# Will this change to a Trainium2 kernel pass its check?

The kernel runs 3 model parts in a row (gemma, jetmoe, whisper) on the 8 cores of one Trainium2 chip. It is written with Tile and Bass and kept as a source tree under src/, which a build step joins into one file. The check builds it, runs it in the instruction-level simulator with the race detector on, and compares the outputs with a reference. The source before the change passes.

## The change

~~~diff
--- a/src/common/plan.py
+++ b/src/common/plan.py
@@ -132,7 +132,7 @@
         "self_pT": 6,
         "self_mix": 5,
         "memT": (0, 1),
-        "kv_beside_sums": (4, 1),
+        "kv_beside_sums": (1, 4),
         "kv": (2, 3, 4),
         "kv_last": (6, 7),
         "columns": (5, 6),
--- a/src/whisper/order.py
+++ b/src/whisper/order.py
@@ -28,16 +28,15 @@
 def first_keys(k, banks):
     k.kv_banks, k.psum = "kv_beside_sums", borrowed(banks)
     k.bg = Background(k, kv_units(k), reads)
-    k.bg.run("T00 T01 k_bias K00 T10 T11 K01 K10 K11")
+    k.bg.run("T00 T01 k_bias T11 T10")
     k.bg.settle()
     k.psum = k.map.bank
 def first_norm(k, meanwhile):
     ln1_normalize(k)
-    k.bg.run("T20 T21")
+    k.bg.run("K00 K01 T20 T21")
     k.bg.settle()
-    k.warm(2, 4)
     ln1_transpose(k)
-    k.bg.run("K20 K21")
+    k.bg.run("K10 K11")
     k.bg.settle()
     out = residual_columns(k)
     project_qkv(k, 0)
@@ -54,35 +53,34 @@
     self_scores(k, 0)
     self_scores(k, 1)
     evacuate_v(k)
-    run("T30 T31 M0")
-    k.warm(1, 0)
+    run("K20 K21 T30")
+    k.warm(1, 1)
     self_softmax(k, 0)
     self_softmax(k, 1)
     self_mix_transpose(k, (0, 1))
-    k.warm(1, 0)
+    k.warm(1, 1)
     self_mix_o(k)
     gather_mix_o(k)
-    run("K30")
+    run("M0")
     self_transposes_c(k)
+    run("T31")
+    self_scores(k, 2)
     run("T40")
-    self_scores(k, 2)
-    run("T41")
     self_softmax(k, 2)
-    run("K31 T50")
+    run("K30 T41")
     self_mix_transpose(k, (2,))
     k.warm(1, 4)
     self_mix_c(k)
     gather_mix_c(k)
     row_tables(k)
     clear_middle_head(k)
-    run("T51 M2 K40")
-    k.bg.settle()
-    swap_k(k, 0, 4)
+    run("K31 T50 K40")
 def first_residual(k):
     run = k.bg.run
-    run("own K41")
+    run("own M2 T51")
+    swap_k(k, 0, 4)
     k.res1 = residual(k, "residual", k.xb, 4, 0, "res1")
-    o_projection(k, lambda: run("K50"), lambda: run("K51"))
+    o_projection(k, lambda: run("K41 K50"), lambda: run("K51"))
 def queries(k):
     bg = k.bg
     bg.run("norms M4 v_bias")
@@ -106,13 +104,13 @@
     swap_v(k, f, f + 1)
 def scores(k):
     cross_scores(k, 0)
-    cross_qc_tile(k)
     cross_softmax(k, 0)
     value(k, 2)
+    value(k, 3)
+    cross_qc_tile(k)
     cross_scores(k, 1)
     cross_softmax(k, 1)
     k.nc.scalar.preload_act_table_set("gelu_apprx_tanh_and_others")
-    value(k, 3)
     value(k, 4, load=False)
     cross_norm(k, 0)
     value(k, 5, load=False)
~~~

## Review

The change alters the bank order of kv_beside_sums in src/common/plan.py and moves background units and attention steps in src/whisper/order.py. Which steps does src/whisper/order.py run, in what order, before and around the moved lines?

~~~text
$ cat -n src/whisper/order.py | sed -n '1,80p'
1	from src.common.order import Background, look_back
2	from src.common.spread import feature_columns
3	from src.common.types import P
4	from src.whisper.columns import co_projection, o_projection, residual
5	from src.whisper.config import NK
6	from src.whisper.cross_attn import (
7	    cross_mix, cross_norm, cross_out, cross_q, cross_q_tiles, cross_qc_tile, cross_scores, cross_softmax,
8	    cross_spread, cross_transpose, fold_cq, spread_cq, swap_cq,
9	)
10	from src.whisper.cross_kv import borrowed, kv_units, reads, swap_k, swap_v
11	from src.whisper.layer_norm import ln1_normalize, ln1_transpose
12	from src.whisper.loads import late_loads
13	from src.whisper.mlp import (
14	    down, exchange_partials, final_residual, fold_up, gather_output, mlp, reduce_columns, store,
15	)
16	from src.whisper.prologue import clear_middle_head, constants, core_registers, qkv_bias, residual_columns, row_tables
17	from src.whisper.self_attn import (
18	    evacuate_qk, evacuate_v, gather_mix_c, gather_mix_o, project_qkv, self_mix_c, self_mix_o, self_mix_transpose,
19	    self_scores, self_softmax, self_transposes, self_transposes_c, swap_c,
20	)
21	def before_x(k):
22	    k.nc.scalar.preload_act_table_set("natural_log_exp_and_others")
23	    constants(k)
24	    core_registers(k)
25	def spread_vectors(k):
26	    feature_columns(k, k.rowsA, k.lnA, k.map.bank("ln_rows", [P, NK, 2]))()
27	    qkv_bias(k)
28	def first_keys(k, banks):
29	    k.kv_banks, k.psum = "kv_beside_sums", borrowed(banks)
30	    k.bg = Background(k, kv_units(k), reads)
31	    k.bg.run("T00 T01 k_bias K00 T10 T11 K01 K10 K11")
32	    k.bg.settle()
33	    k.psum = k.map.bank
34	def first_norm(k, meanwhile):
35	    ln1_normalize(k)
36	    k.bg.run("T20 T21")
37	    k.bg.settle()
38	    k.warm(2, 4)
39	    ln1_transpose(k)
40	    k.bg.run("K20 K21")
41	    k.bg.settle()
42	    out = residual_columns(k)
43	    project_qkv(k, 0)
44	    project_qkv(k, 1)
45	    out()
46	    evacuate_qk(k)
47	    swap_c(k)
48	    project_qkv(k, 2)
49	    meanwhile()
50	    k.kv_banks = "kv"
51	def self_attention(k):
52	    run, k.bg.loads = k.bg.run, late_loads(k)
53	    self_transposes(k)
54	    self_scores(k, 0)
55	    self_scores(k, 1)
56	    evacuate_v(k)
57	    run("T30 T31 M0")
58	    k.warm(1, 0)
59	    self_softmax(k, 0)
60	    self_softmax(k, 1)
61	    self_mix_transpose(k, (0, 1))
62	    k.warm(1, 0)
63	    self_mix_o(k)
64	    gather_mix_o(k)
65	    run("K30")
66	    self_transposes_c(k)
67	    run("T40")
68	    self_scores(k, 2)
69	    run("T41")
70	    self_softmax(k, 2)
71	    run("K31 T50")
72	    self_mix_transpose(k, (2,))
73	    k.warm(1, 4)
74	    self_mix_c(k)
75	    gather_mix_c(k)
76	    row_tables(k)
77	    clear_middle_head(k)
78	    run("T51 M2 K40")
79	    k.bg.settle()
80	    swap_k(k, 0, 4)
~~~

The last lines show first_keys, first_norm and self_attention, with k.kv_banks switching to kv at line 50 after the units of first_norm. How do the remaining steps, from first_residual to the end of the file, follow, and which of them use the moved units?

~~~text
$ cat -n src/whisper/order.py | sed -n '80,159p'
80	    swap_k(k, 0, 4)
81	def first_residual(k):
82	    run = k.bg.run
83	    run("own K41")
84	    k.res1 = residual(k, "residual", k.xb, 4, 0, "res1")
85	    o_projection(k, lambda: run("K50"), lambda: run("K51"))
86	def queries(k):
87	    bg = k.bg
88	    bg.run("norms M4 v_bias")
89	    bg.settle()
90	    swap_k(k, 4, 6)
91	    fold_cq(k)
92	    bg.run("V00 V01")
93	    spread_cq(k)
94	    bg.run("V10")
95	    cross_q(k)
96	    bg.run("V11", load=False)
97	    swap_cq(k)
98	    cross_q_tiles(k)
99	    bg.settle()
100	    swap_v(k, 0, 2)
101	    k.kv_banks = "kv_last"
102	    k.res2 = residual(k, "residual2", k.x1f, 5, 2, "res2", more=6)
103	def value(k, f, load=True):
104	    k.bg.run("V%d0 V%d1" % (f, f), load=load)
105	    k.bg.settle()
106	    swap_v(k, f, f + 1)
107	def scores(k):
108	    cross_scores(k, 0)
109	    cross_qc_tile(k)
110	    cross_softmax(k, 0)
111	    value(k, 2)
112	    cross_scores(k, 1)
113	    cross_softmax(k, 1)
114	    k.nc.scalar.preload_act_table_set("gelu_apprx_tanh_and_others")
115	    value(k, 3)
116	    value(k, 4, load=False)
117	    cross_norm(k, 0)
118	    value(k, 5, load=False)
119	def mix(k):
120	    for j, g in ((0, 0), (1, 0), (0, 1), (1, 1)):
121	        cross_transpose(k, j, g)
122	    k.warm(1, 6)
123	    cross_mix(k, [(g, f) for g in range(2) for f in range(4)] + [(0, 4), (1, 4)], first=True)
124	    cross_norm(k, 1)
125	    cross_spread(k)
126	    k.warm(1, 6)
127	    cross_mix(k, [(0, 5), (1, 5)], last=True)
128	    cross_out(k)
129	def second_residual(k):
130	    k.warm(6, 6)
131	    fold_up(k, (0, 1, 2))
132	    co_projection(k, lambda: k.warm(2, 3))
133	    fold_up(k, (3, 4))
134	    k.stream.behind(k.bg.loads, k.sums_sent)
135	    final_residual(k)
136	    k.warm(4, 6)
137	def mlp_half(k):
138	    mlp(k)
139	    down(k)
140	    exchange_partials(k)
141	    k.ex.settle()
142	    k.warm(6, 5)
143	    reduce_columns(k)
144	    gather_output(k)
145	    look_back(k.nc, [k.x_landing, *k.w_qkv, *k.w_ck, *k.mem[:4], k.w_oO, k.w_oC, k.rowsB, k.rowsO, k.b_up])
146	    look_back(k.nc, [*k.landing, k.hid, k.y3])
147	    store(k)
~~~

The order file shows that the units come from kv_units and run through Background, which also takes reads; both functions are imported from src/whisper/cross_kv.py. Which banks, tiles and copies does each T, K and M unit use there?

~~~text
$ cat -n src/whisper/cross_kv.py | sed -n '1,80p'
1	from itertools import count
2	from src.common.matmul import accumulate, affine, copy, turn
3	from src.common.types import ACT, ALU, BF16, DVE, F32, P, ts
4	from src.whisper.config import HF, NF, NK
5	from src.whisper.prologue import vector_units
6	def borrowed(tiles):
7	    def place(what, shape, dtype, turn):
8	        bank, (p, *dims) = tiles[turn % len(tiles)][:], shape
9	        bank = bank if dtype == F32 else bank.bitcast(dtype)
10	        if len(dims) == 1:
11	            return bank[0:p, 0 : dims[0]]
12	        return bank[0:p, 0 : dims[0] * dims[1]].rearrange("p (a c) -> p a c", a=dims[0])
13	    return place
14	def transpose(k, f, half):
15	    def unit():
16	        pt = k.psum("memT", [P, 5, P], BF16, half)
17	        k.last = turn(k.nc, k.const.ident, [(pt[:, a, :], k.mem[f][:, 5 * half + a :: NK]) for a in range(5)])
18	        dst = k.memT[:, 5 * half : 5 * half + 5, ts(f, P)]
19	        return lambda: copy(k.nc, (DVE, ACT)[half], dst, pt[:])
20	    return unit
21	def k_heads(k, f, n, bank):
22	    cell = {}
23	    dst, bias = k.kn[:, HF * n + 128 * f : HF * n + 128 * f + 128], k.b_ckf[:, n : n + 1]
24	    cols = slice(192 * n, 192 * n + 128)
25	    def multiply(half):
26	        pairs = [(k.w_ck[half][:, a, cols], k.memT[:, 5 * half + a, ts(f, P)]) for a in range(5)]
27	        k.last = accumulate(k.nc, cell["ps"][:], pairs, first=half == 0, last=half == 1)
28	    def first():
29	        cell["ps"] = bank([P, P])
30	        multiply(0)
31	    def second():
32	        multiply(1)
33	        ps = cell["ps"]
34	        if n == 0:
35	            return lambda: k.nc.vector.tensor_scalar(out=dst, in0=ps[:], scalar1=bias, scalar2=None, op0=ALU.add)
36	        return lambda: affine(k.nc, ACT, dst, ps[:], 1.0, bias)
37	    def whole():
38	        first()
39	        return second()
40	    return first, second, whole
41	def k_middle(k, f, bank):
42	    def unit():
43	        ps = bank([P, P])
44	        for a in range(NK):
45	            for b in range(2):
46	                k.nc.tensor.matmul(
47	                    ps[64 * b : 64 * b + 64, :], lhsT=k.w_ck[a // 5][:, a % 5, 128:192],
48	                    rhs=k.memT[:, a, ts(f + b, P)], start=a == 0, stop=a == NK - 1,
49	                )
50	        def out():
51	            for b in range(2):
52	                half = slice(64 * b, 64 * b + 64)
53	                affine(k.nc, ACT, k.kco[0:64, ts(f + b, P)], ps[half, :], 1.0, k.b_ckf[half, 2:3])
54	        return out
55	    return unit
56	def v_frames(k, f, bank):
57	    cell = {}
58	    def pairs(half):
59	        return [(k.memT[:, 5 * half + a, ts(f, P)], k.w_cv[half][:, a, :]) for a in range(5)]
60	    def first():
61	        cell["ps"] = bank([P, 320])
62	        k.last = accumulate(k.nc, cell["ps"][:], pairs(0), last=False)
63	    def second():
64	        ps = cell["ps"]
65	        k.last = accumulate(k.nc, ps[:], pairs(1), first=False)
66	        return lambda: k.nc.vector.tensor_tensor(out=k.vn[:, f, :], in0=ps[:], in1=k.b_cvb[:], op=ALU.add)
67	    return first, second
68	def reads(name, pending):
69	    return pending[0] == "T" and name[0] != "T" and pending[1] == name[1]
70	def kv_units(k):
71	    turns = count()
72	    def bank(shape):
73	        return k.psum(k.kv_banks, shape, F32, next(turns))
74	    units = vector_units(k, bank)
75	    for f in range(NF):
76	        v = v_frames(k, f, bank)
77	        for n in range(2):
78	            units[f"T{f}{n}"] = transpose(k, f, n)
79	            for part, unit in zip(("a", "b", ""), k_heads(k, f, n, bank)):
80	                units[f"K{f}{n}{part}"] = unit
~~~

Lines 71 to 80 of src/whisper/cross_kv.py show one shared turn counter across the kv banks, and line 69 is true for a non-T unit named while a T unit of the same frame digit is pending. How do the end of kv_units, swap_k and swap_v read?

~~~text
$ cat -n src/whisper/cross_kv.py | sed -n '80,130p'
80	                units[f"K{f}{n}{part}"] = unit
81	            units[f"V{f}{n}"] = v[n]
82	        if f % 2 == 0:
83	            units[f"M{f}"] = k_middle(k, f, bank)
84	    return units
85	def swap_k(k, lo, hi):
86	    at = slice(128 * lo, 128 * hi)
87	    def moves(par):
88	        other = (1 - par) * HF
89	        return [
90	            (1, [(k.kx[:, at], k.kn[:, other + 128 * lo : other + 128 * hi]), (k.kcr[0:64, at], k.kco[0:64, at])])
91	        ]
92	    k.ex.swap(moves).wait()
93	def swap_v(k, lo, hi):
94	    tiles = range(lo, hi)
95	    def moves(par):
96	        own, other = (0, 192) if par == 0 else (192, 0)
97	        to_sibling = [(k.vr[:, f, 0:128], k.vn[:, f, other : other + 128]) for f in tiles]
98	        to_sibling += [(k.vr[:, f, 128:192], k.vn[:, f, 128:192]) for f in tiles]
99	        return [(1, to_sibling), (0, [(k.vo[:, f, :], k.vn[:, f, own : own + 128]) for f in tiles])]
100	    k.ex.swap(moves).wait()
~~~

The T units copy on DVE for half 0 and ACT for half 1, at line 19 of src/whisper/cross_kv.py, through a returned lambda. When does Background in src/common/order.py run that lambda, and what does settle do?

~~~text
$ cat -n src/common/order.py | sed -n '1,80p'
1	from concourse import mybir
2	from src.common.types import P
3	def run(steps, count=None):
4	    while count is None or count > 0:
5	        try:
6	            next(steps)
7	        except StopIteration:
8	            return
9	        if count is not None:
10	            count -= 1
11	def start_after(tc, what, earlier, reason="keep bulk loads out of the exchange's way"):
12	    data = mybir.DependencyInfo(mybir.DependencyClass.Sync, mybir.DependencyReason.DATA)
13	    tc.add_manual_dep(what, earlier.ins.name, data, reason=reason)
14	def ignore(tc, later, earlier, reason):
15	    for one in earlier:
16	        tc.declare_no_dep(later.ins, one.ins, reason=reason)
17	def look_back(nc, tiles):
18	    nc.sync.keepalive_nop([nc.sync.lower_ap(tile[:]) for tile in tiles])
19	WIDTH = 512
20	def make_zeros(k, region):
21	    zeros = k.map.tile(region, "zeros", [P, WIDTH])
22	    k.nc.vector.memset(zeros[:], 0.0)
23	    return zeros
24	class Warm:
25	    def __init__(self, k, zeros, place=None):
26	        self.k, self.zeros = k, zeros
27	        self.place = place or (lambda bank: k.map.bank(bank, [P, WIDTH]))
28	    def __call__(self, count, bank):
29	        out, zeros = self.place(bank), self.zeros
30	        for _ in range(count):
31	            self.k.nc.tensor.matmul(out[:], zeros[:, 0:P], zeros[:], start=True, stop=True)
32	class Background:
33	    def __init__(self, k, units, needs):
34	        self.k, self.units, self.needs = k, units, needs
35	        self.evacuate, self.pending = None, ""
36	        self.loads = []
37	    def run(self, names, load=True):
38	        for name in names.split():
39	            assert not self.pending or not self.needs(name, self.pending), (name, self.pending)
40	            after = self.units.pop(name)()
41	            self.settle()
42	            self.evacuate, self.pending = after, name
43	            if self.loads and load:
44	                self.k.stream.behind([self.loads.pop(0)], self.k.last)
45	    def settle(self):
46	        if self.evacuate:
47	            self.evacuate()
48	        self.evacuate, self.pending = None, ""
~~~

The change swaps the pair of kv_beside_sums in src/common/plan.py; the turn that a unit draws from the counter decides its bank among the kv banks, while a T unit takes its memT bank by its half. Which banks do all other PSUM names take in that table?

~~~text
$ cat -n src/common/plan.py | sed -n '100,175p'
100	        "x1T": 0,
101	        "r2": 6,
102	        "w_gate": (4, 2),
103	        "w_up": (5, 3),
104	        "w_gate_section": (0, 2, 4),
105	        "w_up_section": (1, 3, 5),
106	        "y2": (6, 7),
107	    },
108	    "jetmoe": {
109	        "route": 5,
110	        "weigh": 4,
111	        "all": tuple(range(N_BANKS)),
112	        "x_turned": (6, 0),
113	        "shared": (0, 0, 6, 0),
114	        "shared_turned": (6, 7),
115	        "shared_rows": (6, 7),
116	        "gathered": (1, 2, 3, 4, 5, 7),
117	        "dense": (1, 2, 3, 6),
118	        "cut": ({"vector": 0, "scalar": 1}, {"vector": 2, "scalar": 3}, {"vector": 4}, {"scalar": 5}),
119	        "turned": ((6, 7), (6, 7), (6, 7), (6, 7)),
120	        "sums": ({"vector": 0, "scalar": 1}, {"vector": 2, "scalar": 3}, {"vector": 2}, {"scalar": 3}),
121	    },
122	    "whisper": {
123	        "ln_rows": 5,
124	        "b_qkv": 4,
125	        "hT": (7, 5),
126	        "x_own": 4,
127	        "qk": 6,
128	        "v": 7,
129	        "qkT": 5,
130	        "qkcT": 7,
131	        "self_scores": (6, 5, 7),
132	        "self_pT": 6,
133	        "self_mix": 5,
134	        "memT": (0, 1),
135	        "kv_beside_sums": (4, 1),
136	        "kv": (2, 3, 4),
137	        "kv_last": (6, 7),
138	        "columns": (5, 6),
139	        "gram": 7,
140	        "cq_rows": 0,
141	        "cq_gb": 5,
142	        "cq": 7,
143	        "cqT": 7,
144	        "cqcT": 5,
145	        "cross_scores": (0, 3),
146	        "cross_pT": (0, 1, 3, 4),
147	        "norm": 0,
148	        "cross_mix": (2, 5),
149	        "upgb": 4,
150	        "x2T": 7,
151	        "up": (0, 1, 2, 3, 4),
152	        "spread3": 6,
153	        "down": (7, 5, 0),
154	        "reduce": 4,
155	    },
156	}
~~~

The order file uses k.bg, k.warm and settle at many steps and sets k.psum and kv_banks. Where in src/ are these names set and used, and where are first_keys, first_norm and self_attention called?

~~~text
$ grep -rnE 'def warm|kv_banks|k\.psum|first_keys|first_norm|self_attention\(|first_residual|def settle|def bank|k\.warm =|\.last\b' src
src/jetmoe/order.py:27:    k.warm = Warm(k, make_zeros(k, "zeros"), lambda bank: k.bank[bank])
src/jetmoe/order.py:112:def settle(k):
src/whisper/cross_attn.py:13:    k.last = accumulate(nc, rows[:], pairs + [(k.second[:], k.b_cq[:])])
src/whisper/cross_kv.py:16:        pt = k.psum("memT", [P, 5, P], BF16, half)
src/whisper/cross_kv.py:17:        k.last = turn(k.nc, k.const.ident, [(pt[:, a, :], k.mem[f][:, 5 * half + a :: NK]) for a in range(5)])
src/whisper/cross_kv.py:27:        k.last = accumulate(k.nc, cell["ps"][:], pairs, first=half == 0, last=half == 1)
src/whisper/cross_kv.py:62:        k.last = accumulate(k.nc, cell["ps"][:], pairs(0), last=False)
src/whisper/cross_kv.py:65:        k.last = accumulate(k.nc, ps[:], pairs(1), first=False)
src/whisper/cross_kv.py:72:    def bank(shape):
src/whisper/cross_kv.py:73:        return k.psum(k.kv_banks, shape, F32, next(turns))
src/whisper/order.py:28:def first_keys(k, banks):
src/whisper/order.py:29:    k.kv_banks, k.psum = "kv_beside_sums", borrowed(banks)
src/whisper/order.py:33:    k.psum = k.map.bank
src/whisper/order.py:34:def first_norm(k, meanwhile):
src/whisper/order.py:50:    k.kv_banks = "kv"
src/whisper/order.py:51:def self_attention(k):
src/whisper/order.py:81:def first_residual(k):
src/whisper/order.py:101:    k.kv_banks = "kv_last"
src/schedule.py:21:    before_x, first_keys, first_norm, first_residual, mix, mlp_half as whisper_mlp, queries, scores, second_residual,
src/schedule.py:98:    first_keys(w, [j.bank[b] for b in j.map.banks("turned")[0]])
src/schedule.py:111:    first_norm(w, lambda: last_sums(j))
src/schedule.py:114:    self_attention(w)
src/schedule.py:115:    first_residual(w)
src/gemma/order_attention.py:22:    k.warm = Warm(k, make_zeros(k, "w2"))
src/common/arena.py:33:    def bank(self, layer, bank, shape, dtype, name):
src/common/arena.py:47:    def banks(self, what):
src/common/arena.py:49:    def bank(self, what, shape, dtype=F32, turn=0):
src/common/order.py:44:                self.k.stream.behind([self.loads.pop(0)], self.k.last)
src/common/order.py:45:    def settle(self):
src/common/exchange.py:97:    def settle_root(self):
src/common/exchange.py:110:    def settle(self):
~~~

The table gives memT banks 0 and 1, the diff turns kv_beside_sums from 4 then 1 into 1 then 4, and Background emits an evacuation in settle, which run calls after the next unit's matmuls and which the order file also calls directly. How do bank and banks in src/common/arena.py place tiles?

~~~text
$ cat -n src/common/arena.py | sed -n '1,80p'
1	from src.common.plan import BANKS, BANK_BYTES, N_BANKS, PLAN, SBUF_BYTES
2	from src.common.types import BF16, F32, I32
3	_BYTES = {BF16: 2, F32: 4, I32: 4}
4	_ALIGN = 32
5	def bytes_of(shape, dtype):
6	    size = _BYTES[dtype]
7	    for n in shape[1:]:
8	        size *= n
9	    return -(-size // _ALIGN) * _ALIGN
10	class Arena:
11	    def __init__(self, sbuf, psum):
12	        self.sbuf, self.psum = sbuf, psum
13	        self.claims = {}
14	        self.names = set()
15	        self.bank_tiles = 0
16	    def claim(self, layer, region):
17	        key = layer, region
18	        if key not in self.claims:
19	            start, size = PLAN[layer][region]
20	            assert start % _ALIGN == 0 and start + size <= SBUF_BYTES, key
21	            for other, (lo, hi, _) in self.claims.items():
22	                assert start + size <= lo or hi <= start, f"{key} lies on {other}, which is not free"
23	            self.claims[key] = [start, start + size, 0]
24	        return self.claims[key]
25	    def tile(self, layer, region, name, shape, dtype):
26	        claim, size = self.claim(layer, region), bytes_of(shape, dtype)
27	        start, end, used = claim
28	        assert start + used + size <= end, f"{layer} {region}: no room for {name}, {used} + {size} of {end - start}"
29	        assert (layer, name) not in self.names, f"two tiles of {layer} are named {name}"
30	        self.names.add((layer, name))
31	        claim[2] += size
32	        return self.sbuf.tile(list(shape), dtype, name=f"{layer}_{name}", offset=start + used)
33	    def bank(self, layer, bank, shape, dtype, name):
34	        assert 0 <= bank and bank + -(-bytes_of(shape, dtype) // BANK_BYTES) <= N_BANKS
35	        self.bank_tiles += 1
36	        return self.psum.tile(list(shape), dtype, name=f"{layer}_{name}_{self.bank_tiles}", offset=bank * BANK_BYTES)
37	class Space:
38	    def __init__(self, arena, layer):
39	        self.arena, self.layer = arena, layer
40	    def tile(self, region, name, shape, dtype=BF16):
41	        return self.arena.tile(self.layer, region, name, shape, dtype)
42	    def tiles(self, region, specs):
43	        return {name: self.tile(region, name, *spec) for name, *spec in specs}
44	    def free(self, *regions):
45	        for region in regions:
46	            del self.arena.claims[self.layer, region]
47	    def banks(self, what):
48	        return BANKS[self.layer][what]
49	    def bank(self, what, shape, dtype=F32, turn=0):
50	        bank = BANKS[self.layer].get(what, what)
51	        bank = bank[turn % len(bank)] if isinstance(bank, tuple) else bank
52	        return self.arena.bank(self.layer, bank, shape, dtype, what)
~~~

The grep shows first_keys at line 98 with the borrowed turned banks 6 and 7, and first_norm at line 111 of src/schedule.py with last_sums of the jetmoe layer. Which jetmoe steps stand between them, and what else runs around?

~~~text
$ cat -n src/schedule.py | sed -n '60,135p'
60	    load_flag(j)
61	    place_last_bank(j)
62	    turn_half(j, 1, 1)
63	    shared_tile(j, 0)
64	    gather(j, 2)
65	    turn_half(j, 2, 0)
66	    shared_tile(j, 1)
67	    turn_half(j, 2, 1)
68	    end_gemma(g)
69	def jetmoe(g, j, w):
70	    store_gemma(g, range(NT - 1))
71	    look_back(g.nc, [g.out_all[NT - 1]])
72	    add_slots(j, RING)
73	    load_ring(j, EARLY, RING)
74	    store_gemma(g, [NT - 1])
75	    last_tiles(j)
76	    g.map.free("rows")
77	    j.map.free("hidden")
78	    fall_back(j)
79	    j.map.free("keep", "temp")
80	    place_x(w)
81	    gate_projection(j, w.x_landing)
82	    load_ring(j, RING, URGENT)
83	    up_projection(j)
84	def jetmoe_to_whisper(j, w):
85	    def hand_on(k, i):
86	        cols = batch_columns(i)
87	        n = min(cols.stop, D_WHISPER) - cols.start
88	        if n > 0:
89	            to_everyone(k.ex, w.x_landing, slice(cols.start, cols.start + n), k.near[i][0:OWN:TB, 0, 0:n])
90	    rows(j)
91	    place_first(w)
92	    place_keys(w)
93	    load_keys(w)
94	    load_ring(j, URGENT, None)
95	    load_first(w)
96	    w.warm = Warm(w, j.warm.zeros)
97	    before_x(w)
98	    first_keys(w, [j.bank[b] for b in j.map.banks("turned")[0]])
99	    for i in range(LAST):
100	        sum_batch(j, i)
101	        hand_on(j, i)
102	    handed_on = j.last_sum
103	    last_rows(j)
104	    spread_vectors(w)
105	    place_middle(w)
106	    load_second(w, handed_on)
107	    open_exchange(w)
108	    collect_first(j)
109	def whisper(j, w):
110	    place_small(w)
111	    first_norm(w, lambda: last_sums(j))
112	    end(j)
113	    place_late(w)
114	    self_attention(w)
115	    first_residual(w)
116	    store(j, 0)
117	    queries(w)
118	    settle(j)
119	    scores(w)
120	    store(j, 1)
121	    store(j, 2)
122	    mix(w)
123	    second_residual(w)
124	    whisper_mlp(w)
125	def run_program(g, j, w):
126	    gemma(g, j)
127	    gemma_to_jetmoe(g, j)
128	    jetmoe(g, j, w)
129	    jetmoe_to_whisper(j, w)
130	    whisper(j, w)
~~~

The unit table of kv_units starts from vector_units in src/whisper/prologue.py, which holds k_bias, own, norms and v_bias. How many kv bank turns does each take?

~~~text
$ cat -n src/whisper/prologue.py | sed -n '1,80p'
1	import concourse.bass as bass
2	from src.common.constants import select
3	from src.common.matmul import copy, product, turn
4	from src.common.registers import by_core
5	from src.common.spread import feature_columns, gather_columns, spread_row
6	from src.common.types import ACT, ALU, AX, BF16, DVE, P, PE
7	from src.whisper.config import CW, EPS, HF, MASKED, NA, NB, NK, T, TC
8	def core_registers(k):
9	    values = dict(
10	        o_at=lambda r: 32 * (r % 2), c_at=lambda r: 128 - 128 * (r % 2), col0=lambda r: CW * r,
11	        k_at=lambda r: HF * (r % 2), t_at=lambda r: TC * (r % 2),
12	    )
13	    for name, value in by_core(k, PE, k.nc.tensor, values).items():
14	        setattr(k, name, value)
15	def constants(k):
16	    nc = k.nc
17	    nc.gpsimd.memset(k.mask[:], 0.0)
18	    select(nc, k.mask[:], ALU.is_ge, MASKED, 0, 1, -1)
19	    nc.vector.memset(k.second[:, 0:1], 0.0)
20	    nc.vector.memset(k.second[:, 1:2], 1.0)
21	    nc.vector.memset(k.eps[:], EPS)
22	    for t in (k.QA, k.QB, k.QC):
23	        nc.vector.memset(t[:], 0.0)
24	    with nc.allow_low_precision("sums of one 1 and zeros"):
25	        by_row = k.const.ident[:].rearrange("p (r s) -> p s r", s=16)
26	        nc.vector.tensor_reduce(out=k.every16[:], in_=by_row, axis=AX, op=ALU.add)
27	def clear_middle_head(k):
28	    for t in (k.kco, k.kcr):
29	        k.nc.gpsimd.memset(t[64:128, :], 0.0)
30	def row_tables(k):
31	    nc = k.nc
32	    nc.gpsimd.memset(k.sel[:], 1.0)
33	    nc.gpsimd.memset(k.tok[:], 0.0)
34	    nc.gpsimd.memset(k.tokC[:], 0.0)
35	    for j, n in enumerate((NA, NB)):
36	        select(nc, k.sel[:, j, 0:64], ALU.is_ge, 0.0, n - 1, -1, 0)
37	        select(nc, k.sel[:, j, 64:128], ALU.is_ge, 0.0, -n, 1, 0)
38	        cols = k.tok[:, j, 0:NA] if j == 0 else k.tok[:, j, NA:T]
39	        select(nc, cols, ALU.not_equal, 1.0, 0, 1, -1)
40	        select(nc, cols, ALU.not_equal, 1.0, -n, 1, -1)
41	    select(nc, k.tokC[:], ALU.not_equal, 1.0, -2 * NB, 1, -1)
42	def qkv_bias(k):
43	    ps = k.map.bank("b_qkv", [T, 3, CW])
44	    spread_row(k, ps[:], k.b_qkv[:])
45	    copy(k.nc, ACT, k.b_qkvb[:], ps[:])
46	def own_columns(k, m):
47	    return bass.ds(k.col0 + m, CW // 2, 2)
48	def residual_columns(k):
49	    pt = k.map.bank("x_own", [80, 2, T], BF16)
50	    turn(k.nc, k.const.ident, [(pt[:, m, :], k.x[:, own_columns(k, m)]) for m in range(2)])
51	    return lambda: copy(k.nc, DVE, k.xb[:], pt[:])
52	def vector_units(k, bank):
53	    nc = k.nc
54	    def k_bias():
55	        ps = bank([P, 3])
56	        for n in range(2):
57	            gather_columns(k, ps[:, n : n + 1], k.b_ck[:, 192 * n : 192 * n + 128])
58	        for lo in (0, 64):
59	            gather_columns(k, ps[lo : lo + 64, 2:3], k.b_ck[:, 128:192])
60	        return lambda: copy(nc, DVE, k.b_ckf[:], ps[:])
61	    def norms():
62	        return feature_columns(k, k.rowsB, k.lnB, bank([P, NK, 4]))
63	    def own():
64	        ps = bank([80, 2, 7])
65	        for m in range(2):
66	            product(nc, ps[:, m, 0:4], k.rowsB[:, own_columns(k, m)], k.const.ident[:4, :4])
67	            gather_columns(k, ps[:, m, 4:7], k.rowsO[:, m::2])
68	        return lambda: copy(nc, DVE, k.own[:], ps[:])
69	    def v_bias():
70	        ps = bank([P, 320])
71	        spread_row(k, ps[:], k.b_cv[:])
72	        return lambda: copy(nc, ACT, k.b_cvb[:], ps[:])
73	    return dict(k_bias=k_bias, norms=norms, own=own, v_bias=v_bias)
~~~

The change runs cross_qc_tile after value(k, 2) and value(k, 3) and not right after cross_scores(k, 0). Which tiles and banks do cross_scores, cross_qc_tile and cross_softmax in src/whisper/cross_attn.py use?

~~~text
$ cat -n src/whisper/cross_attn.py | sed -n '1,80p'
1	import concourse.bass as bass
2	from src.common.exchange import slots
3	from src.common.matmul import accumulate, copy, product, scaled_sum, turn
4	from src.common.norms import exponentials, negative_max
5	from src.common.spread import split
6	from src.common.types import ACT, ALU, BF16, DVE, F32, P
7	from src.whisper.config import CW, HF, NA, NB, NK, SCALE, T, TC
8	from src.whisper.layer_norm import token_stats
9	def fold_cq(k):
10	    nc = k.nc
11	    rows = k.map.bank("cq_rows", [2, CW])
12	    pairs = [(k.lnB[:, a, 0:2], k.w_cq[:, a, :]) for a in range(NK)]
13	    k.last = accumulate(nc, rows[:], pairs + [(k.second[:], k.b_cq[:])])
14	    full = k.map.tile("late1", "cq_full", [2, CW], F32)
15	    copy(nc, DVE, full[:], rows[:])
16	    split(nc, k.cq_rows[:, 0, :], k.cq_rows[:, 1, :], full[:])
17	    for n in range(2):
18	        copy(nc, DVE, k.row_of[:, n, :], k.const.ident[0:2, n : n + 1].broadcast_to([2, T]))
19	def spread_cq(k):
20	    ps = k.map.bank("cq_gb", [T, 2, CW])
21	    for n in range(2):
22	        accumulate(k.nc, ps[:, n, :], [(k.row_of[:, n, :], k.cq_rows[:, part, :]) for part in range(2)])
23	    copy(k.nc, ACT, k.cq_gb[:], ps[:])
24	def cross_q(k):
25	    nc = k.nc
26	    ps = k.map.bank("cq", [T, CW])
27	    accumulate(nc, ps[:], [(k.X1[:, a, :], k.w_cq[:, a, :]) for a in range(NK)])
28	    nmean, rstd = token_stats(k, k.ST1, "ln2")
29	    tmp = k.map.tile("late1", "cq_tmp", [T, CW], F32)
30	    scaled_sum(nc, tmp[:], k.cq_gb[:, 0, :], nmean, ps[:])
31	    scaled_sum(nc, k.cq[:], tmp[:], rstd, k.cq_gb[:, 1, :])
32	def cross_q_tiles(k):
33	    pt = k.map.bank("cqT", [P, T], BF16)
34	    turn(k.nc, k.const.ident, [(pt[:], k.cq[:, bass.ds(k.o_at, 128)])])
35	    for tile, n, cols in ((k.QA, NA, slice(0, NA)), (k.QB, NB, slice(NA, T))):
36	        for h in range(2):
37	            p = slice(64 * h, 64 * h + 64)
38	            copy(k.nc, DVE, tile[p, n * h : n * h + n], pt[p, cols])
39	def cross_qc_tile(k):
40	    ptc = k.map.bank("cqcT", [64, TC])
41	    product(k.nc, ptc[:], k.cqc[:], k.const.ident[:T, bass.ds(k.t_at, TC)])
42	    copy(k.nc, DVE, k.QC[0:64, 2 * NB : 120], ptc[:])
43	def cross_scores(k, j):
44	    s = k.map.bank("cross_scores", [120, 3, 512], turn=j)
45	    flat = s[:].rearrange("p b n -> p (b n)")
46	    q = (k.QA, k.QB)[j]
47	    for lo, hi in ((0, 512), (512, 768), (768, 1024), (1024, 1280), (1280, 1536)):
48	        at = lo % HF
49	        if lo < HF:
50	            parts = [(q[:], k.kn[:, bass.ds(k.k_at + at, hi - lo)]), (k.QC[:], k.kco[:, at : at + hi - lo])]
51	        else:
52	            parts = [(q[:], k.kx[:, at : at + hi - lo]), (k.QC[:], k.kcr[:, at : at + hi - lo])]
53	        accumulate(k.nc, flat[:, lo:hi], parts[: 1 + j])
54	    k.scores = flat
55	def cross_softmax(k, j):
56	    jj, w = slice(j, j + 1), 2 * HF // (1 + j)
57	    negative_max(k.nc, k.c_nm[:, jj], k.c_mx[:, jj], k.scores, SCALE)
58	    for n in range(1 + j):
59	        cols = slice(w * n, w * n + w)
60	        exponentials(k.nc, k.P[j][:, cols], k.scores[:, cols], k.c_nm[:, jj], SCALE, k.c_sum[:, j + n : j + n + 1])
61	def cross_transpose(k, j, g):
62	    nc = k.nc
63	    pp = k.map.bank("cross_pT", [P, 6, 120], BF16, turn=2 * j + g)
64	    keys = [slice(128 * kt, 128 * kt + 128) for kt in range(6 * g, 6 * g + 6)]
65	    turn(nc, k.const.ident, [(pp[:, n, :], k.P[j][:, cols]) for n, cols in enumerate(keys)])
66	    dst = k.PT[:, 6 * g : 6 * g + 6, 0:192].rearrange("p n (h t) -> p n h t", h=2)
67	    if j == 0:
68	        copy(nc, DVE, dst[:, :, :, 0:NA], pp[:].rearrange("p n (h t) -> p n h t", h=2))
69	    else:
70	        copy(nc, DVE, dst[:, :, :, NA:T], pp[:, :, 0 : 2 * NB].rearrange("p n (h t) -> p n h t", h=2))
71	        copy(nc, ACT, k.PT[:, 6 * g : 6 * g + 6, 192:240], pp[:, :, 2 * NB : 120])
72	def cross_norm(k, j):
73	    nc = k.nc
74	    if j:
75	        nc.vector.tensor_tensor(out=k.c_sum[:, 1:2], in0=k.c_sum[:, 1:2], in1=k.c_sum[:, 2:3], op=ALU.add)
76	    rl = k.c_rl[:, j : j + 1]
77	    nc.vector.reciprocal(out=rl, in_=k.c_sum[:, j : j + 1])
78	    nc.vector.tensor_scalar_mul(k.c_R[:, j, :], k.tok[:, j, :], rl)
79	    if j:
80	        nc.vector.tensor_scalar_mul(k.c_RC[:], k.tokC[:], rl)
~~~

Those files show one turn per K, M, k_bias, own, norms, v_bias and V pair, and cqcT on bank 5 beside cross_scores from banks 0 and 3, three banks each. Lines 39 to 54 of src/whisper/cross_attn.py show that cross_scores reads QC for j equal to 1, not for 0. The new first_residual leaves T51 on bank 1 unevacuated while residual runs, and o_projection now runs K41 and K50 in its first call. Which banks do residual and o_projection in src/whisper/columns.py take, and when do they call the functions?

~~~text
$ cat -n src/whisper/columns.py | sed -n '1,80p'
1	from src.common.matmul import scaled_sum
2	from src.common.norms import share_sums
3	from src.common.types import ALU, F32, N_CORES
4	from src.whisper.config import D, T
5	def residual(k, region, res, bias, gain, name, more=None):
6	    nc = k.nc
7	    scaled = k.map.tile(region, name + "_g", [80, 2, T], F32)
8	    def each(out, in_, n, op):
9	        for m in range(2):
10	            nc.vector.tensor_scalar(
11	                out=out[:, m, :], in0=in_[:, m, :], scalar1=k.own[:, m, n : n + 1], scalar2=None, op0=op
12	            )
13	    each(res, res, bias, ALU.add)
14	    each(scaled, res, gain, ALU.mult)
15	    final = res
16	    if more is not None:
17	        final = k.map.tile(region, name + "_f", [80, 2, T], F32)
18	        each(final, res, more, ALU.add)
19	    return res, scaled, k.own[:, :, gain], final
20	def project_columns(k, region, tiles, res, name, X, ST, waiting, meanwhile):
21	    nc, split = k.nc, N_CORES
22	    full_res, scaled, gain, final_res = res
23	    half, raw = (k.map.tile(region, name + s, [80, 2, T]) for s in "hr")
24	    yps = [k.map.bank("columns", [80, T], turn=m) for m in range(2)]
25	    order = [(m, n) for m in range(2) for n in range(split)]
26	    order += [(m, n) for m in range(2) for n in range(split, len(tiles))]
27	    for m, n in order:
28	        if (m, n) == (0, split):
29	            waiting()
30	        w, act = tiles[n]
31	        nc.tensor.matmul(yps[m][:], lhsT=w[:, m::2], rhs=act, start=n == 0, stop=n == len(tiles) - 1)
32	    for m in range(2):
33	        scaled_sum(nc, half[:, m, :], yps[m][:], gain[:, m : m + 1], scaled[:, m, :])
34	    gather_x(k, half, X)
35	    for m in range(2):
36	        nc.vector.tensor_tensor(out=raw[:, m, :], in0=yps[m][:], in1=full_res[:, m, :], op=ALU.add)
37	    meanwhile()
38	    scratch = [k.map.tile(region, name + s, shape, F32) for s, shape in (("_st", [T, 2]), ("_junk", [T, T]))]
39	    share_sums(k, k.ex, "gram", raw, D, scratch, ST)
40	    k.sums_sent = k.ex.last_send
41	    full = k.map.tile(region, name + "_full", [80, 2, T], F32)
42	    for m in range(2):
43	        nc.vector.tensor_tensor(out=full[:, m, :], in0=yps[m][:], in1=final_res[:, m, :], op=ALU.add)
44	    return full
45	def gather_x(k, half, dst):
46	    k.ex.everyone(
47	        dst[:].rearrange("p (a m) t -> p a (m t)", m=2), half[:].rearrange("q m t -> q (m t)"),
48	        repeat="R (s a) f -> S (R s) a f", sizes=dict(s=16, a=5),
49	    ).wait()
50	def o_projection(k, waiting, meanwhile):
51	    tiles = [(k.w_oO[:, r, :], k.MO[:, r, :]) for r in range(N_CORES)]
52	    tiles += [(k.w_oC[:, q, :], k.MC[:, q, :]) for q in range(2)]
53	    k.x1f = project_columns(k, "residual", tiles, k.res1, "x1", k.X1, k.ST1, waiting, meanwhile)
54	def co_projection(k, meanwhile):
55	    tiles = [(k.w_coO[:, r, :], k.CO[:, r, :]) for r in range(N_CORES)]
56	    tiles += [
57	        (k.w_coC[:, i, :], k.CM[:, 2 * i : 2 * i + 2, :].rearrange("p r t -> p (r t)")) for i in range(4)
58	    ]
59	    k.x2f = project_columns(k, "residual2", tiles, k.res2, "x2", k.X2, k.ST2, lambda: None, meanwhile)
~~~

The lines show columns on banks 5 and 6. The hazards of banks, copies and swaps close on the lines read; Tile's own lowering was not opened. Does the changed kernel pass the check?

## Verdict

1. The change moves T, K and M units, swaps two banks, drops a warm-up and moves cross_qc_tile and value(k, 3).
2. Background.run (src/common/order.py 38-42) emits each copy after the next unit's matmuls, so in the borrowed run, whose units share two tiles, neighbours need different banks. The borrowed run is T00 6, T01 7, k_bias 6, T11 7, T10 6. In first_norm: K00 4, K01 1, T20 0, T21 1, K10 4, K11 1; K01's copy precedes T21.
3. From K20, turns 5 to 15 on (2, 3, 4) give K20 4, K21 2, M0 3, K30 4, K31 2, K40 3, own 4, M2 2, K41 3, K50 4, K51 2; each earlier copy is emitted first. warm(1, 1) falls while T30 holds bank 0.
4. Each K or M follows its T copies. M2's copy is emitted in T51's run, before swap_k(0, 4), which sends frames 0 to 3; K40 writes frame 4. T51's copy is emitted by K41's run, before K50; residual uses no bank and columns uses 5 and 6.
5. cross_qc_tile still precedes cross_scores(k, 1), the QC reader; bank 5 is copied first, and V uses 6 and 7. Swap order is unchanged.
6. Heaviest risk, a bank reused before its copy, does not fire. Tile's lowering was not read and stays open, weighed as unlikely to fail.

Forecast: passes.

## The check

~~~text
tile_stack_gemma_jetmoe_whisper_b.py: 50 modules, 3269 lines
Relative error of output 0 in the simulator: 7.878e-03
Relative error of output 1 in the simulator: 8.921e-03
Relative error of output 2 in the simulator: 1.002e-02
1 passed
~~~

## What the pass rests on

The changed kernel passed, with relative errors 7.878e-03, 8.921e-03 and 1.002e-02. The moved cross_qc_tile opens cqcT on bank 5, which the second cross_scores tile also covers. Which lines of lib/concourse/tile.py say how a tile at an offset waits for the slot of another live tile?

~~~text
$ grep -rnE 'waiting for tile slot|tile slot|def release|_release|last_use|overlap' lib/concourse/tile.py
(library or docs, not printed)
~~~

The passing order has value(k, 2) and value(k, 3) before cross_qc_tile, and swap_k moved into first_residual, where it still follows M2 and T51. Which pages of docs/ describe tile slots, their release and a scheduler deadlock for overlapping tiles?

~~~text
$ grep -rnE 'releas|slot|deadlock' docs
(library or docs, not printed)
~~~

The matching lines of lib/concourse/tile.py did not settle it; docs/SKILL.md line 167 points to pool.tile with an offset for a kernel short of SBUF or PSUM in which certain tiles are not live at the same time. Which lines of lib/concourse state what a tile with an offset waits for?

~~~text
$ grep -rnE 'offset=N|`offset`|offset=.*(live|wait|releas|byte)|(live|wait|releas).*offset=' lib/concourse
(library or docs, not printed)
~~~

The last lines of lib/concourse did not state what a tile with an offset waits for, so the slot rule is unread. In the kernel, cross_qc_tile writes QC and opens cqcT on bank 5 before cross_scores(k, 1) opens banks 3 to 5. What does the check report when these two calls change places?

The change moves cross_qc_tile as late as just before cross_scores(k, 1). That order guards two things: the QC columns that the second scores read, and bank 5, which cqcT takes and the second scores tile then covers. With the two calls in the other order, cqcT needs bank 5 while the scores tile is still to be read by cross_softmax(k, 1). The copy from cqcT then stands ahead of the softmax maximum, so Tile's scheduler should find a cycle of tile slots at the build.

~~~diff
--- a/src/whisper/order.py
+++ b/src/whisper/order.py
@@ -107,8 +107,8 @@
     cross_softmax(k, 0)
     value(k, 2)
     value(k, 3)
+    cross_scores(k, 1)
     cross_qc_tile(k)
-    cross_scores(k, 1)
     cross_softmax(k, 1)
     k.nc.scalar.preload_act_table_set("gelu_apprx_tanh_and_others")
     value(k, 4, load=False)
~~~

Likely a deadlock at the build: Tile's scheduler should report a wait for the tile slot of cqcT on bank 5, which the second cross_scores tile holds until cross_softmax(k, 1) has read it.

~~~text
tile_stack_gemma_jetmoe_whisper_b.py: 50 modules, 3269 lines
E   concourse.bass_interp.DeadlockException: Deadlock detected!
E   Tile whisper_cqcT_172_10078 (needed by I-10079, InstMatmult from src/common/matmul.py:12) is waiting for a slot of tag 'offset=10240 bytes=2048 bufs=1 align_bytes=32' of pool 'psum' (bufs=1); live tiles on the bytes of that tag's free slots: whisper_cross_scores_171_10067.
E   If tiles on the same bytes must be live at the same time, give one of them other bytes, for example with offset= or a larger ring window.
Core 0 deadlocked waiting for tile slot whisper_cqcT_172_10078 (space=PSUM, bytes=262144, tag=Some("offset=10240 bytes=2048 bufs=1 align_bytes=32_psum_98")) in I-10079
(cores stuck: [0]; every core's waits and its program are in check.log)
1 failed
~~~

## Why

In src/whisper/order.py the changed scores() still calls cross_qc_tile before cross_scores(k, 1): cqcT on PSUM bank 5 is copied into QC (src/whisper/cross_attn.py line 42) before the second cross_scores tile, on banks 3 to 5, is opened. That kernel passed. With only these two calls exchanged, Tile's scheduler reported a deadlock at the build: cqcT waited for the slot at offset 10240, on whose bytes cross_scores was live. There cross_softmax(k, 1), which reads that tile, was called after cross_qc_tile. The two runs isolate this order alone; the rest of the change passed along with it and is not isolated.

In these runs the kernel held where cqcT was opened and copied before the second cross_scores tile was opened, and failed where cqcT was opened between that tile and its softmax.

Read before the verdict: src/whisper/order.py:1-80, src/whisper/order.py:80-159, src/whisper/cross_kv.py:1-80, src/whisper/cross_kv.py:80-130, src/common/order.py:1-80, src/common/plan.py:100-175, src/common/arena.py:1-80, src/schedule.py:60-135, src/whisper/prologue.py:1-80, src/whisper/cross_attn.py:1-80, src/whisper/columns.py:1-80.
